# Will this change to a Trainium2 kernel pass its check?

The kernel runs 3 model parts in a row (gptneo, difft, gpt2xl) on the 8 cores of one Trainium2 chip. It is written with Tile and Bass and kept as a source tree under src/, which a build step joins into one file. The check builds it, runs it in the instruction-level simulator with the race detector on, and compares the outputs with a reference. The source before the change passes.

## The change

~~~diff
--- a/src/common/ctx.py
+++ b/src/common/ctx.py
@@ -1,7 +1,6 @@
 import concourse.bass as bass
 from src.common.arena import BANKS, Arena
 from src.common.exchange import Mesh
-from src.common.pipeline import Pipeline
 from src.common.stream import Stream
 from src.common.types import BF16, F32
 class Ctx:
@@ -18,7 +17,6 @@
         self.arena = Arena(stack.enter_context(tc.sbuf_pool(name="arena", bufs=1)), buffers, order)
         self.stream, self.mesh = Stream(self), Mesh(self)
         self.psum = {kind: stack.enter_context(tc.psum_pool(name=f"ps_{kind}", bufs=n)) for kind, n in BANKS.items()}
-        self.pipe = Pipeline(self)
     def mm(self, kind="mm"):
         return self.psum[kind].tile([128, 512], F32, name=f"bank_{kind}", tag=kind)
     def tp(self):
--- a/src/common/pipeline.py
+++ /dev/null
@@ -1,36 +0,0 @@
-from src.common.types import F32
-BANKS = 3
-class Pipeline:
-    def __init__(self, ctx):
-        self.ctx = ctx
-        self.full, self.act, self.dve = (ctx.tc.alloc_semaphore(f"pipe_{n}") for n in ("full", "act", "dve"))
-    def run(self, name, outs, ks, weight, moving, n, empty, tiles, engines="ad"):
-        ctx, ks, counts, last = self.ctx, list(ks), {"a": 0, "d": 0}, []
-        nc = ctx.nc
-        handles = {"a": (nc.scalar, self.act), "d": (nc.vector, self.dve)}
-        banks = [ctx.psum["mm"].tile([128, 512], F32, name="bank_mm", tag="mm") for _ in range(BANKS)]
-        written = [*(b[:] for b in banks), *tiles]
-        for k in ks:
-            moving(k)
-        done = {}
-        with ctx.tc.tile_critical(name=name, done=done):
-            for i, (m, rows) in enumerate(outs):
-                bank, by = banks[i % BANKS], engines[i % len(engines)]
-                if i >= BANKS:
-                    reader, count = last[i - BANKS]
-                    nc.tensor.wait_ge(handles[reader][1], count)
-                for k in ks:
-                    mm = nc.tensor.matmul(bank[0:rows, 0:n], lhsT=weight(k, m), rhs=moving(k), start=k == ks[0], stop=k == ks[-1])
-                mm.then_inc(self.full, 1)
-                engine, sem = handles[by]
-                engine.wait_ge(self.full, i + 1)
-                empty(engine, m, bank[0:rows, 0:n]).then_inc(sem, 1)
-                counts[by] += 1
-                last.append((by, counts[by]))
-            done[(self.full, len(outs))] = []
-            for by, count in counts.items():
-                if count:
-                    done[(handles[by][1], count)] = written
-def copy(engine, out, in_):
-    return engine.copy(out=out, in_=in_) if hasattr(engine, "activation") else engine.tensor_copy(out=out, in_=in_)
-
--- a/src/difft/ffn.py
+++ b/src/difft/ffn.py
@@ -1,6 +1,5 @@
 from src.common.evac import evac
 from src.common.matmul import weights_still
-from src.common.pipeline import copy
 from src.common.types import ACTF, ALU, BF16, F32
 from src.difft.config import HID, KD, KF, tokens
 def up(ctx, c):
@@ -24,12 +23,4 @@
         evac(ctx, sums.out(d), bank.rearrange("p (s n) -> p s n", s=8))
         sums.filled(d)
     yield from weights_still(ctx, [(d, 128) for d in range(KD)], range(KF), lambda k, d: ctx.dw["dn"](k)[:, d * 128 : (d + 1) * 128], lambda k: hid[:, k, :], n, done)
-def down_whole(ctx, c):
-    sums, hid = ctx.ex[f"d.d.{c}"], ctx.arena[f"d.hid.{c}"]
-    def empty(engine, d, bank):
-        return copy(engine, sums.out(d), bank.rearrange("p (s n) -> p s n", s=8))
-    for p in range(sums.pieces):
-        blocks, tile = sums.piece(p)
-        ctx.pipe.run(f"d_d_{c}_{p}", [(d, 128) for d in blocks], range(KF), lambda k, d: ctx.dw["dn"](k)[:, d * 128 : (d + 1) * 128], lambda k: hid[:, k, :], tokens(c), empty, [tile[:]])
-        sums.filled(blocks[-1])
 
--- a/src/difft/oproj.py
+++ b/src/difft/oproj.py
@@ -1,7 +1,6 @@
 from src.common.evac import evac
 from src.common.matmul import weights_still
 from src.common.norm import norm
-from src.common.pipeline import copy
 from src.common.types import BF16, F32
 from src.difft.config import CHUNKS, D, EPS, KD, OWN, first_slot, slots, tokens
 def project(ctx, c):
@@ -11,14 +10,6 @@
         evac(ctx, sums.out(d).rearrange("p s (g i) -> p g s i", g=g), bank.rearrange("p (g s i) -> p g s i", g=g, s=8))
         sums.filled(d)
     yield from weights_still(ctx, [(d, 128) for d in range(KD)], range(2), lambda h, d: ctx.dw["o"](h)[:, d * 128 : (d + 1) * 128], lambda h: mixT[:, h, :], n, done)
-def project_whole(ctx, c):
-    sums, mixT, g = ctx.ex[f"d.o.{c}"], ctx.arena[f"d.mixT.{c}"], len(CHUNKS[c])
-    def empty(engine, d, bank):
-        return copy(engine, sums.out(d).rearrange("p s (g i) -> p g s i", g=g), bank.rearrange("p (g s i) -> p g s i", g=g, s=8))
-    for p in range(sums.pieces):
-        blocks, tile = sums.piece(p)
-        ctx.pipe.run(f"d_o_{c}_{p}", [(d, 128) for d in blocks], range(2), lambda h, d: ctx.dw["o"](h)[:, d * 128 : (d + 1) * 128], lambda h: mixT[:, h, :], tokens(c), empty, [tile[:]])
-        sums.filled(blocks[-1])
 def middle(ctx, c):
     a, nc, n = ctx.arena, ctx.nc, slots(c)
     x1, y, s0 = a.new(f"d.x1.{c}", [128, KD, n], F32), a.new(f"d.yo.{c}", [128, KD, n], BF16), first_slot(c)
--- a/src/gpt2xl/ffn.py
+++ b/src/gpt2xl/ffn.py
@@ -1,4 +1,5 @@
 from src.common.evac import evac
+from src.common.matmul import weights_still
 from src.common.norm import blocks
 from src.common.transpose import turn
 from src.common.types import ACTF, BF16
@@ -7,11 +8,12 @@
 from src.gpt2xl.qkv import sequences
 def up(ctx):
     hid, w, outs = ctx.arena.new("x.hid", [128, KF, B], BF16), ctx.xw["up"], blocks(HID)
-    ctx.act_set, width = None, dict(outs)
-    def empty(_, f, bank):
+    width = dict(outs)
+    def done(f, bank):
         n = bank.shape[0]
-        return ctx.nc.scalar.activation(out=hid[0:n, f, :], in_=bank, func=ACTF.Gelu_apprx_tanh, bias=ctx.x("b_up", f)[0:n, :], scale=1.0)
-    ctx.pipe.run("x_up", outs, range(KD), lambda k, f: w(k)[:, f * 128 : f * 128 + width[f]], sequences(ctx.ex["x.h1"]), B, empty, [hid[:]], engines="a")
+        ctx.act_set = None
+        ctx.nc.scalar.activation(out=hid[0:n, f, :], in_=bank, func=ACTF.Gelu_apprx_tanh, bias=ctx.x("b_up", f)[0:n, :], scale=1.0)
+    yield from weights_still(ctx, outs, range(KD), lambda k, f: w(k)[:, f * 128 : f * 128 + width[f]], sequences(ctx.ex["x.h1"]), B, done)
 def down(ctx):
     w, hid, rows = ctx.xw["dn"], ctx.arena["x.hid"], dict(blocks(HID))
     yield from partial(ctx, "x.d", range(KF), lambda k, d, n: w(k)[:, d * 128 : d * 128 + n], lambda k: hid[0 : rows[k], k, :])
--- a/src/gptneo/oproj.py
+++ b/src/gptneo/oproj.py
@@ -1,7 +1,6 @@
 from src.common.evac import evac
 from src.common.matmul import weights_still
 from src.common.norm import mean_of, norm, spread
-from src.common.pipeline import copy
 from src.common.types import BF16, F32
 from src.gptneo.config import CHUNKS, D, EPS, HEADS, KD, OWN, slots, tokens
 def project(ctx, c):
@@ -11,21 +10,13 @@
         evac(ctx, sums.out(d).rearrange("p s (g i) -> p g s i", g=g), bank.rearrange("p (g s i) -> p g s i", g=g, s=8))
         sums.filled(d)
     yield from weights_still(ctx, [(d, 128) for d in range(KD)], range(HEADS), lambda h, d: ctx.gw["o"](h)[:, d * 128 : (d + 1) * 128], lambda h: mixT[:, h, :], n, done)
-def project_whole(ctx, c):
-    sums, mixT, g = ctx.ex[f"g.o.{c}"], ctx.arena[f"g.mixT.{c}"], len(CHUNKS[c])
-    def empty(engine, d, bank):
-        return copy(engine, sums.out(d).rearrange("p s (g i) -> p g s i", g=g), bank.rearrange("p (g s i) -> p g s i", g=g, s=8))
-    for p in range(sums.pieces):
-        blocks, tile = sums.piece(p)
-        ctx.pipe.run(f"g_o_{c}_{p}", [(d, 128) for d in blocks], range(HEADS), lambda h, d: ctx.gw["o"](h)[:, d * 128 : (d + 1) * 128], lambda h: mixT[:, h, :], tokens(c), empty, [tile[:]])
-        sums.filled(blocks[-1])
 def middle(ctx, c):
     a, nc, n = ctx.arena, ctx.nc, slots(c)
     x1, y = a.new(f"g.x1.{c}", [128, KD, n], F32), a.new(f"g.yo.{c}", [128, KD, n], BF16)
     yield from ctx.ex[f"g.o.{c}"].sums(y)
     own = slice(CHUNKS[c][0] * OWN, CHUNKS[c][0] * OWN + n)
     mean = mean_of(ctx, y, D, n, plus=a["g.xmean"][:, own])
-    nc.gpsimd.tensor_add(out=x1[:], in0=y[:], in1=a["g.xT"][:, :, own])
+    nc.vector.tensor_add(out=x1[:], in0=y[:], in1=a["g.xT"][:, :, own])
     yield from norm(ctx, ctx.ex[f"g.h1.{c}"], x1, D, n, EPS, ctx.g("g_m"), ctx.g("b_m"), mean)
     nc.gpsimd.tensor_add(out=x1[:], in0=x1[:], in1=spread(ctx.g("b_down"), n))
 
--- a/src/schedule.py
+++ b/src/schedule.py
@@ -37,7 +37,7 @@
 def g_ob(c):
     d_load.weights1(c)
     weave(g_attn.attention(c, "b"), (g_oproj.middle(c, "a"), 1, 1.3))
-    g_oproj.project_whole(c, "b")
+    run(g_oproj.project(c, "b"))
 def g_fa(c):
     weave(chain(g_ffn.up(c, "a"), g_ffn.down(c, "a")), (g_oproj.middle(c, "b"), 9, 2.5), (g_finish.sums(c, "a"), 28, 4))
 def g_ub(c):
@@ -64,7 +64,7 @@
     c.stores.append(("y0b", [y0, y1], sent, [token_tiles(c, 0, g_config.CHUNKS["b"], g_config.OWN), token_tiles(c, 1, d_config.CHUNKS["a"], d_config.OWN)]))
 def d_ab(c):
     x_load.weights_o(c)
-    d_oproj.project_whole(c, "b")
+    run(d_oproj.project(c, "b"))
 def x_a(c):
     weave(chain(x_attn.attention(c), x_oproj.project(c)), (d_oproj.middle(c, "b"), 8, 1.5))
 def d_ub(c):
@@ -74,11 +74,10 @@
     output.store(c, *c.stores.pop())
     weave(d_ffn.up(c, "b"), (x_oproj.middle(c), 3, 2))
 def d_db(c):
-    d_ffn.down_whole(c, "b")
+    run(d_ffn.down(c, "b"))
 def x_f(c):
     x_ffn.open_rows(c)
-    x_ffn.up(c)
-    weave(x_ffn.down(c), (d_finish.finish(c, "b"), 1, 4))
+    weave(chain(x_ffn.up(c), x_ffn.down(c)), (d_finish.finish(c, "b"), 8, 4))
 def end(c):
     y1 = Output(c, 1, "d.nat.b", d_config.slots("b"), d_config.D)
     run(y1.turn(c.arena["d.y.b"], y1.width))
~~~

## Review

The change removes the pipeline module and its hand-counted semaphores, returns four stages to weights_still, moves one addition in gptneo to the vector engine, and reweaves x_f. Which stages does src/schedule.py hold, and which weaves do they use?

~~~text
$ cat -n src/schedule.py | sed -n '1,80p'
1	from src.common import consts, output
2	from src.common.order import chain, lazily, part, run, weave
3	from src.common.output import Output, token_tiles
4	from src.common.shared import open_exchange
5	from src.difft import attn as d_attn, config as d_config, ffn as d_ffn, finish as d_finish, load as d_load, oproj as d_oproj, qkv as d_qkv
6	from src.gpt2xl import attn as x_attn, config as x_config, ffn as x_ffn, load as x_load, oproj as x_oproj, qkv as x_qkv
7	from src.gptneo import attn as g_attn, config as g_config, ffn as g_ffn, finish as g_finish, load as g_load, oproj as g_oproj, qkv as g_qkv
8	def start(c):
9	    g_load.rows(c)
10	    consts.make(c)
11	    g_load.columns(c)
12	    g_qkv.layer_norm(c)
13	    weights = g_load.weights1(c)
14	    run(part(weights, 4))
15	    g_load.more_columns(c)
16	    d_load.small(c)
17	    c.stream.gate(c.ex["g.h0.a"].exchange.got[1])
18	    run(weights)
19	    x_load.small(c)
20	    c.stream.gate(c.ex["g.h0.b"].exchange.got[1])
21	    c.down = g_load.weights_down(c)
22	    run(g_load.weights2(c), g_load.weights_up(c), part(c.down, 2))
23	def prepare(c):
24	    c.g.turn()
25	    yield True
26	    yield from g_load.residual(c)
27	    yield True
28	    d_load.work(c)
29	    yield True
30	    c.x.turn()
31	def g_qa(c):
32	    weave(g_qkv.qkv(c, "a"), (prepare(c), 4, 1))
33	def g_qb(c):
34	    weave(g_qkv.qkv(c, "b"), (chain(g_attn.attention(c, "a"), g_oproj.project(c, "a")), 1, 0.8))
35	    c.stream.gate(c.ex["g.o.a"].exchange.got[1])
36	    run(c.down)
37	def g_ob(c):
38	    d_load.weights1(c)
39	    weave(g_attn.attention(c, "b"), (g_oproj.middle(c, "a"), 1, 1.3))
40	    g_oproj.project_whole(c, "b")
41	def g_fa(c):
42	    weave(chain(g_ffn.up(c, "a"), g_ffn.down(c, "a")), (g_oproj.middle(c, "b"), 9, 2.5), (g_finish.sums(c, "a"), 28, 4))
43	def g_ub(c):
44	    y = Output(c, 0, "g.nat.a", g_config.slots("a"), g_config.D)
45	    weave(g_ffn.up(c, "b"), (chain(g_finish.finish(c, "a"), y.turn(c.arena["g.y.a"], y.width)), 4, 1), (d_qkv.qkv(c, "a"), 11, 1.2))
46	    c.stream.gate(c.ex["d.h0.a"].exchange.got[1])
47	    d_load.weights2(c)
48	    sent = output.send(c, "y0a", [y])
49	    c.stores = [("y0a", [y], sent, [token_tiles(c, 0, g_config.CHUNKS["a"], g_config.OWN)])]
50	def g_db(c):
51	    x_load.raw_keys(c)
52	    weave(g_ffn.down(c, "b"), (chain(d_attn.attention(c, "a"), d_oproj.project(c, "a")), 1, 0.9), (d_oproj.middle(c, "a"), 13, 1), (g_finish.sums(c, "b"), 13, 3))
53	    output.store(c, *c.stores.pop())
54	def d_fa(c):
55	    weave(chain(x_load.keys(c), d_ffn.up(c, "a"), d_ffn.down(c, "a")), (g_finish.finish(c, "b"), 6, 2))
56	    x_load.weights1(c)
57	    c.stream.gate(c.ex["d.h0.b"].exchange.got[1])
58	    x_load.values(c)
59	def d_qb(c):
60	    y0, y1 = Output(c, 0, "g.nat.b", g_config.slots("b"), g_config.D), Output(c, 1, "d.nat.a", d_config.slots("a"), d_config.D)
61	    main = chain(d_qkv.qkv(c, "b"), y0.turn(c.arena["g.y.b"], y0.width), lazily(lambda: y1.turn(c.arena["d.y.a"], y1.width)), x_qkv.qkv(c))
62	    weave(main, (chain(d_finish.finish(c, "a"), x_qkv.first_norm(c)), 8, 1), (d_attn.attention(c, "b"), 5, 2.5))
63	    sent = output.send(c, "y0b", [y0, y1])
64	    c.stores.append(("y0b", [y0, y1], sent, [token_tiles(c, 0, g_config.CHUNKS["b"], g_config.OWN), token_tiles(c, 1, d_config.CHUNKS["a"], d_config.OWN)]))
65	def d_ab(c):
66	    x_load.weights_o(c)
67	    d_oproj.project_whole(c, "b")
68	def x_a(c):
69	    weave(chain(x_attn.attention(c), x_oproj.project(c)), (d_oproj.middle(c, "b"), 8, 1.5))
70	def d_ub(c):
71	    c.stream.gate(c.ex["d.h1.b"].exchange.got[1])
72	    x_load.weights2(c)
73	    x_load.weights3(c)
74	    output.store(c, *c.stores.pop())
75	    weave(d_ffn.up(c, "b"), (x_oproj.middle(c), 3, 2))
76	def d_db(c):
77	    d_ffn.down_whole(c, "b")
78	def x_f(c):
79	    x_ffn.open_rows(c)
80	    x_ffn.up(c)
~~~

The lines gave the stage functions, with x_f calling x_ffn.up directly; the arena order was not shown there. How do chain, weave and run drive the generators, and what does the weave in x_f with start 8 mean?

~~~text
$ cat -n src/common/order.py | sed -n '1,70p'
1	def run(*stages):
2	    for stage in stages:
3	        for _ in stage:
4	            pass
5	def weave(main, *sides):
6	    due = [float(start) for _, start, _ in sides]
7	    open_ = [True] * len(sides)
8	    for unit, _ in enumerate(main, 1):
9	        for n, (stage, _, every) in enumerate(sides):
10	            while open_[n] and unit >= due[n]:
11	                open_[n] = next(stage, None) is not None
12	                due[n] += every
13	    for n, (stage, _, _) in enumerate(sides):
14	        if open_[n]:
15	            run(stage)
16	def chain(*stages):
17	    for stage in stages:
18	        yield from stage
19	def part(stage, units):
20	    for _ in range(units):
21	        if next(stage, None) is None:
22	            return
23	        yield True
24	def lazily(make):
25	    yield from make()
~~~

weave advances the main stage a unit, then every side that is due, and drains the rest at the end. Which banks, start and stop flags and yields does weights_still use, and when does it call done?

~~~text
$ cat -n src/common/matmul.py | sed -n '1,70p'
1	UNIT = 8
2	def weights_still(ctx, outs, ks, weight, moving, n, done, kind="mm", lead=0, pieces=1, unit=UNIT):
3	    count, ks = 0, list(ks)
4	    cut = len(ks) // pieces
5	    groups = [outs[:lead]] * bool(lead) + [[o] for o in outs[lead:]]
6	    for group in groups:
7	        banks = [ctx.mm(kind) for _ in group]
8	        for piece in range(pieces if len(group) > 1 else 1):
9	            part = ks[piece * cut : (piece + 1) * cut] if len(group) > 1 else ks
10	            for (m, rows), bank in zip(group, banks):
11	                for k in part:
12	                    ctx.nc.tensor.matmul(bank[0:rows, 0:n], lhsT=weight(k, m), rhs=moving(k), start=k == ks[0], stop=k == ks[-1])
13	                    count += 1
14	                    if k != ks[-1] and count % unit == 0:
15	                        yield True
16	                if part[-1] == ks[-1]:
17	                    done(m, bank[0:rows, 0:n])
18	                    if count % unit == 0:
19	                        yield True
20	def tokens_still(ctx, tokens, rows, ks, cols, weight, done):
21	    banks = {c: ctx.mm(kind) for c, _, kind in cols}
22	    for i, k in enumerate(ks):
23	        for c, width, _ in cols:
24	            ctx.nc.tensor.matmul(banks[c][0:rows, 0:width], lhsT=tokens(k), rhs=weight(k, c), start=i == 0, stop=i == len(ks) - 1)
25	        if i % 4 == 3 and i < len(ks) - 1:
26	            yield True
27	    for c, width, _ in cols:
28	        done(c, banks[c][0:rows, 0:width])
29	    yield True
~~~

With its default unit, weights_still yields after each 8th matmul, and it calls done after a block's last. What do open_rows, up and down of x_ffn touch?

~~~text
$ cat -n src/gpt2xl/ffn.py | sed -n '1,50p'
1	from src.common.evac import evac
2	from src.common.norm import blocks
3	from src.common.transpose import turn
4	from src.common.types import ACTF, BF16
5	from src.gpt2xl.config import B, D, HID, KD, KF, OWN, OWNERS
6	from src.gpt2xl.oproj import partial
7	from src.gpt2xl.qkv import sequences
8	def up(ctx):
9	    hid, w, outs = ctx.arena.new("x.hid", [128, KF, B], BF16), ctx.xw["up"], blocks(HID)
10	    ctx.act_set, width = None, dict(outs)
11	    def empty(_, f, bank):
12	        n = bank.shape[0]
13	        return ctx.nc.scalar.activation(out=hid[0:n, f, :], in_=bank, func=ACTF.Gelu_apprx_tanh, bias=ctx.x("b_up", f)[0:n, :], scale=1.0)
14	    ctx.pipe.run("x_up", outs, range(KD), lambda k, f: w(k)[:, f * 128 : f * 128 + width[f]], sequences(ctx.ex["x.h1"]), B, empty, [hid[:]], engines="a")
15	def down(ctx):
16	    w, hid, rows = ctx.xw["dn"], ctx.arena["x.hid"], dict(blocks(HID))
17	    yield from partial(ctx, "x.d", range(KF), lambda k, d, n: w(k)[:, d * 128 : d * 128 + n], lambda k: hid[0 : rows[k], k, :])
18	def open_rows(ctx):
19	    every = ctx.arena.new("x.all", [OWN, 8, D], BF16)
20	    ctx.ex["x.all"] = ctx.mesh.open("x.all", [every])
21	def finish(ctx):
22	    a, nc, n = ctx.arena, ctx.nc, OWN
23	    y, rows = a.new("x.y", [128, KD, n], BF16), a.new("x.rows", [n, D], BF16)
24	    yield from ctx.ex["x.d"].sums(y)
25	    nc.vector.tensor_add(out=y[:], in0=y[:], in1=a["x.x1"][:])
26	    for d0, d1 in ((0, 8), (8, 12)):
27	        evac(ctx, rows[:, d0 * 128 : d1 * 128].rearrange("p (b r) -> p b r", r=128), turn(ctx, [y[:, d, :] for d in range(d0, d1)], 128, n))
28	    evac(ctx, rows[:, 1536:D], turn(ctx, [y[0:64, 12, :]], 64, n)[:, 0, :])
29	    ctx.ex["x.all"].gather(0, rows[:])
30	def store(ctx):
31	    ctx.ex["x.all"].wait(ctx.nc.sync, 0)
32	    ctx.nc.sync.dma_start(out=ctx.outs[2].rearrange("(r j) d -> j r d", j=OWN), in_=ctx.arena["x.all"][:, 0:OWNERS, :])
~~~

open_rows allocates x.all in the arena, up allocates x.hid and now runs inside the main chain, and up reads the exchange x.h1 through sequences. Hazards to settle: arena overlap, exchange waits, engine order, PSUM banks. Next is the exchange side: which semaphores and queues do gather and wait use?

~~~text
$ cat -n src/common/exchange.py | sed -n '1,80p'
1	from contextlib import contextmanager
2	from src.common.types import GROUPS
3	STEPS, SENDS = 8, 14
4	class Exchange:
5	    def __init__(self, mesh, name, tiles):
6	        self.mesh, self.name, self.tiles, self.waited, self.arrived, self.got = mesh, name, tiles, False, {}, {}
7	        ctx = mesh.ctx
8	        self.ready = ctx.tc.alloc_semaphore(f"ready_{name}", fresh=True)
9	        with mesh.section(f"open_{name}", [t[:] for t in tiles]):
10	            signal = ctx.nc.gpsimd.remote_sem_update_broadcast(self.ready, mesh.signalled, release=[t[:] for t in tiles], bir_kernel_barrier=GROUPS if mesh.first else None)
11	        self.all_ready = signal.ins.remote_sem_inc()
12	        mesh.signals += signal.ins.local_sem_inc()
13	        mesh.first = False
14	    def _send(self, piece, send, **pattern):
15	        mesh, tile = self.mesh, self.tiles[piece]
16	        arrived = mesh.ctx.tc.alloc_semaphore(f"got_{self.name}_{piece}", fresh=True)
17	        slot = mesh.slot()
18	        local = mesh.sent[slot]
19	        with mesh.section(f"send_{self.name}_{piece}", [tile[:], send]):
20	            if not self.waited:
21	                mesh.ctx.nc.gpsimd.wait_ge(self.ready, self.all_ready)
22	            go = mesh.ctx.nc.gpsimd.remote_dma_broadcast_einops(tile[:], send, arrived, local, **pattern)
23	        self.waited, self.arrived[piece] = True, (arrived, go.ins.remote_sem_inc())
24	        self.got[piece] = self.arrived[piece]
25	        mesh.counts[slot] += go.ins.local_sem_inc()
26	        mesh.flying.append((mesh.phase, f"{self.name}_{piece}", local, mesh.counts[slot], send))
27	    def scatter(self, piece, send):
28	        self._send(piece, send, rearrange="R p S f -> S p R f")
29	    def gather(self, piece, send):
30	        self._send(piece, send, repeat="R p f -> S p R f")
31	    def wait(self, engine, piece):
32	        if piece in self.arrived:
33	            (sem, count), tile = self.arrived.pop(piece), self.tiles[piece][:]
34	            self.mesh.await_(engine, f"{self.name}_{piece}", sem, count, tile)
35	class Mesh:
36	    def __init__(self, ctx):
37	        self.ctx, self.first, self.count, self.phase, self.flying = ctx, True, 0, 0, []
38	        self.signals, self.signalled = 0, ctx.tc.alloc_semaphore("signalled")
39	        self.ring = [ctx.tc.alloc_semaphore(f"step_{i}") for i in range(STEPS)]
40	        self.sent, self.counts, self.sends = [ctx.tc.alloc_semaphore(f"sent_{i}") for i in range(SENDS)], [0] * SENDS, 0
41	    def _step(self):
42	        self.count += 1
43	        return self.ring[self.count % STEPS]
44	    def slot(self):
45	        self.sends += 1
46	        slot = self.sends % SENDS
47	        while any(f[2] is self.sent[slot] for f in self.flying):
48	            self.retire(1)
49	        return slot
50	    @contextmanager
51	    def section(self, name, tensors):
52	        step = self._step()
53	        with self.ctx.tc.tile_critical(name=name, done={(step, 1): tensors}):
54	            yield
55	            self.ctx.nc.gpsimd.nop().then_inc(step, 1)
56	    def await_(self, engine, name, sem, count, tensor):
57	        step = self._step()
58	        with self.ctx.tc.tile_critical(name=f"wait_{name}", done={(step, 1): [tensor]}):
59	            engine.clobber_nop([engine.lower_ap(tensor)])
60	            engine.wait_ge(sem, count).then_inc(step, 1)
61	    def retire(self, count):
62	        for _, name, sem, total, send in self.flying[:count]:
63	            self.await_(self.ctx.nc.gpsimd, f"sent_{name}", sem, total, send)
64	        del self.flying[:count]
65	    def next_phase(self):
66	        self.retire(sum(f[0] < self.phase for f in self.flying))
67	        self.phase += 1
68	    def close(self):
69	        self.retire(len(self.flying))
70	        with self.section("close", []):
71	            self.ctx.nc.gpsimd.wait_ge(self.signalled, self.signals)
72	    def open(self, name, tiles):
73	        return Exchange(self, name.replace(".", "_"), tiles)
~~~

Each mesh section increments one of eight ring semaphores, STEPS = 8, and passes it as done with count 1 to tile_critical. How do out, filled, piece and sums in the shared classes send the pieces, and which engine waits?

~~~text
$ cat -n src/common/shared.py | sed -n '1,80p'
1	from src.common.types import BF16
2	def _tiles(ctx, name, shape, pieces):
3	    size = 2
4	    for s in shape:
5	        size *= s
6	    return [ctx.arena.piece(name, p * size, [128, *shape], BF16) for p in range(pieces)]
7	class Gathered:
8	    def __init__(self, ctx, send, recv, k, n, pieces):
9	        self.ctx, self.pieces, self.per, self.n = ctx, pieces, k // pieces, n
10	        self.mine = _tiles(ctx, send, (self.per, n), pieces)
11	        self.all = _tiles(ctx, recv, (8, self.per * n), pieces)
12	        self.exchange = ctx.mesh.open(recv, self.all)
13	    def own(self, p):
14	        return self.mine[p]
15	    def span(self, p):
16	        return p * self.per, (p + 1) * self.per
17	    def send(self, p):
18	        self.exchange.gather(p, self.mine[p][:].rearrange("p k n -> p (k n)"))
19	    def received(self, p):
20	        self.exchange.wait(self.ctx.nc.vector, p)
21	        return self.all[p][:].rearrange("p r (k n) -> p r k n", n=self.n)
22	    def __call__(self, k):
23	        self.exchange.wait(self.ctx.nc.tensor, k // self.per)
24	        return self.all[k // self.per][:].rearrange("p r (k n) -> p r k n", n=self.n)[:, :, k % self.per, :]
25	class Summed:
26	    def __init__(self, ctx, send, recv, k, n, pieces):
27	        self.ctx, self.pieces, self.per, self.n = ctx, pieces, k // pieces, n
28	        self.parts = _tiles(ctx, send, (8, self.per, n), pieces)
29	        self.all = _tiles(ctx, recv, (8, self.per * n), pieces)
30	        self.exchange = ctx.mesh.open(recv, self.all)
31	    def out(self, d):
32	        return self.parts[d // self.per][:, :, d % self.per, :]
33	    def piece(self, p):
34	        return range(p * self.per, (p + 1) * self.per), self.parts[p]
35	    def filled(self, d):
36	        if d % self.per == self.per - 1:
37	            p = d // self.per
38	            self.exchange.scatter(p, self.parts[p][:].rearrange("p s d n -> p s (d n)"))
39	    def sums(self, y):
40	        for p in range(self.pieces):
41	            out = y[:, p * self.per : (p + 1) * self.per, :].rearrange("p k n -> p (k n)")
42	            self.exchange.wait(self.ctx.nc.vector, p)
43	            add, recv = self.ctx.nc.vector.tensor_add, self.all[p]
44	            add(out=recv[:, 0:4, :], in0=recv[:, 0:4, :], in1=recv[:, 4:8, :])
45	            add(out=recv[:, 0:2, :], in0=recv[:, 0:2, :], in1=recv[:, 2:4, :])
46	            add(out=out, in0=recv[:, 0, :], in1=recv[:, 1, :])
47	            if p < self.pieces - 1:
48	                yield True
49	KINDS = {"tokens": Gathered, "sums": Summed}
50	def open_exchange(ctx, name):
51	    kind, *plan = ctx.plans[name]
52	    ctx.ex[name] = KINDS[kind](ctx, *plan)
~~~

Summed.filled scatters a piece once its last block was copied, and vector waits in sums; Gathered waits on tensor in __call__ and on vector in received. Both tie the wait to the receive tile of the piece. In x_f the side is the difft finish. Which buffers, banks and waits does it use beside up and down?

~~~text
$ grep -rnE . src/difft/finish.py
1:from src.common.types import BF16
2:from src.difft.config import KD, slots
3:def finish(ctx, c):
4:    a, n = ctx.arena, slots(c)
5:    y = a.new(f"d.y.{c}", [128, KD, n], BF16)
6:    yield from ctx.ex[f"d.d.{c}"].sums(y)
7:    ctx.nc.vector.tensor_add(out=y[:], in0=y[:], in1=a[f"d.x1.{c}"][:])
~~~

finish takes no bank and works on the vector engine with sums and d.x1, so x_f gains no PSUM contention from it. What is the phase list after line 76, which exchanges does each phase open, and what does the end stage touch?

~~~text
$ cat -n src/schedule.py | sed -n '76,125p'
76	def d_db(c):
77	    d_ffn.down_whole(c, "b")
78	def x_f(c):
79	    x_ffn.open_rows(c)
80	    x_ffn.up(c)
81	    weave(x_ffn.down(c), (d_finish.finish(c, "b"), 1, 4))
82	def end(c):
83	    y1 = Output(c, 1, "d.nat.b", d_config.slots("b"), d_config.D)
84	    run(y1.turn(c.arena["d.y.b"], y1.width))
85	    sent = output.send(c, "y1b", [y1])
86	    run(x_ffn.finish(c))
87	    output.store(c, "y1b", [y1], sent, [token_tiles(c, 1, d_config.CHUNKS["b"], d_config.OWN)], strip=y1.width)
88	    x_ffn.store(c)
89	PHASES = [
90	    ("load", ("g.h0.a", "g.h0.b"), lambda c: start(c)),
91	    ("g.qa", (), lambda c: g_qa(c)),
92	    ("g.qb", ("g.o.a", "g.h1.a"), lambda c: g_qb(c)),
93	    ("g.ob", ("g.o.b",), lambda c: g_ob(c)),
94	    ("g.fa", ("g.h1.b", "g.d.a"), lambda c: g_fa(c)),
95	    ("g.ub", ("d.h0.a",), lambda c: g_ub(c)),
96	    ("g.db", ("g.d.b", "d.o.a", "d.h1.a"), lambda c: g_db(c)),
97	    ("d.fa", ("d.h0.b", "d.d.a"), lambda c: d_fa(c)),
98	    ("d.qb", ("x.h0",), lambda c: d_qb(c)),
99	    ("d.ab", ("d.o.b",), lambda c: d_ab(c)),
100	    ("x.a", ("d.h1.b", "x.o"), lambda c: x_a(c)),
101	    ("d.ub", ("x.h1", "d.d.b"), lambda c: d_ub(c)),
102	    ("d.db", ("x.d",), lambda c: d_db(c)),
103	    ("x.f", (), lambda c: x_f(c)),
104	    ("end", (), lambda c: end(c)),
105	]
106	ORDER = [name for name, _, _ in PHASES]
107	def trace(ctx):
108	    with ctx.tc.manual_schedule():
109	        for _, exchanges, phase in PHASES:
110	            for name in exchanges:
111	                open_exchange(ctx, name)
112	            phase(ctx)
113	            ctx.mesh.next_phase()
114	        ctx.mesh.close()
~~~

The phases run under manual_schedule, so the traced order is likely the engine order, and x.h1 and d.d.b are opened at d.ub, x.d at d.db, before x_f. Which spans does gpt2xl/config.py give x.hid, x.all and the x weights?

~~~text
$ grep -rnE . src/gpt2xl/config.py
1:B, D, E, PAST, HID, QKV = 48, 1600, 64, 128, 800, 256
2:KD, KF = -(-D // 128), -(-HID // 128)
3:EPS, SCALE = 1e-5, 0.125
4:KEYS, PITCH = PAST + 1, PAST + 2
5:GROUP, ZPITCH = 16, 16 * 34
6:STAGE, RUN = 8, 8
7:OWN, OWNERS = 8, 6
8:SLOTS = KD * OWN
9:BUFFERS = {
10:    "x.wqkv": (KD * 3 * QKV * 2, "d.fa", "x.a"),
11:    "x.wo": (2 * D * 2, "d.ab", "x.a"),
12:    "x.wup": (KD * HID * 2, "d.ub", "x.f"),
13:    "x.wdn": (KF * D * 2, "d.ub", "x.f"),
14:    "x.cols": (91 * 4, "g.qa", "end"),
15:    "x.cols.rows": (256, "load", "g.qa"),
16:    "x.mask": (4, "load", "x.a"),
17:    "x.kv": (B * 512, "g.db", "x.a"),
18:    "x.kT": (2 * B * PITCH * 2, "d.fa", "x.a"),
19:    "x.qz": (6 * ZPITCH * 2, "d.qb", "x.a"),
20:    "x.x3": (SLOTS * 2, "d.qb", "x.a"),
21:    "x.hs": (SLOTS * 2, "d.qb", "x.a"),
22:    "x.h": (8 * SLOTS * 2, "d.qb", "x.a"),
23:    "x.x3b": (SLOTS * 4, "d.qb", "d.ub"),
24:    "x.mean": (OWN * 4, "d.qb", "d.ub"),
25:    "x.qT": (2 * B * 4, "d.qb", "x.a"),
26:    "x.vT": (2 * B * 4, "d.qb", "x.a"),
27:    "x.mixT": (2 * B * 2, "x.a", "x.a"),
28:    "x.so": (8 * SLOTS * 2, "x.a", "d.ub"),
29:    "x.ro": (8 * SLOTS * 2, "x.a", "d.ub"),
30:    "x.yo": (SLOTS * 2, "d.ub", "d.ub"),
31:    "x.x1": (SLOTS * 4, "d.ub", "end"),
32:    "x.hs2": (SLOTS * 2, "d.ub", "x.f"),
33:    "x.h2": (8 * SLOTS * 2, "d.ub", "x.f"),
34:    "x.hid": (KF * B * 2, "x.f", "x.f"),
35:    "x.sd": (8 * SLOTS * 2, "d.db", "end"),
36:    "x.rd": (8 * SLOTS * 2, "d.db", "end"),
37:    "x.y": (SLOTS * 2, "end", "end"),
38:    "x.rows": (D * 2, "end", "end"),
39:    "x.all": (8 * D * 2, "x.f", "end"),
40:}
(48 lines in all)
~~~

x.hid lives in x.f, x.h2 and the up and down weights end at x.f, and x.sd and x.rd reach the end stage. Which spans cover d.x1.b, d.y.b and the buffers of d.d.b and d.o.b while scatter and sums use them?

~~~text
$ cat -n src/difft/config.py | sed -n '1,70p'
1	T, D, HID, E, VE = 512, 1536, 512, 96, 192
2	KD, KF = D // 128, HID // 128
3	EPS, SCALE, OUT_SCALE, LAM0 = 1e-5, 0.102062073, 0.4, 0.6
4	CHUNKS = {"a": (0,), "b": (1, 2, 3)}
5	OWN = 16
6	def tokens(c):
7	    return 128 * len(CHUNKS[c])
8	def slots(c):
9	    return OWN * len(CHUNKS[c])
10	def first_slot(c):
11	    return OWN if c == "a" else 0
12	_AT = {"a": dict(rd0="d.fa", h01="g.db", o1="d.fa", dn1="d.qb", mid1="d.fa", h0="g.ub", qkv="g.ub", att="g.db", o="g.db", mid="g.db", up="d.fa", dn="d.fa", fin="d.qb", out="d.qb", out1="d.ab"),
13	       "b": dict(rd0="d.ub", h01="d.qb", o1="x.a", dn1="x.f", mid1="d.ub", h0="d.fa", qkv="d.qb", att="d.qb", o="d.ab", mid="x.a", up="d.ub", dn="d.db", fin="x.f", out="end", out1="end")}
14	def _per_chunk(name, size, first, last):
15	    return {f"d.{name}.{c}": (size(c), _AT[c].get(first, first), _AT[c].get(last, last)) for c in CHUNKS}
16	BUFFERS = {
17	    "d.wqkv": (KD * 576 * 2, "g.ob", "d.qb"),
18	    "d.wo": (2 * D * 2, "g.ob", "d.ab"),
19	    "d.wgu": (KD * 2 * HID * 2, "g.ub", "d.ub"),
20	    "d.wdn": (KF * D * 2, "g.ub", "d.db"),
21	    "d.cols": (24 * 4, "g.qa", "x.a"),
22	    "d.cols.rows": (256, "load", "g.qa"),
23	    "d.raw": (768 + 384, "load", "g.qa"),
24	    "d.trig": (4 * 2 * 48 * 2, "load", "d.qb"),
25	    "d.gh": (VE * 4, "g.qa", "d.ab"),
26	    "d.cut": (4, "g.qa", "d.ab"),
27	    "d.kT": (2 * T * 2, "g.ub", "d.ab"),
28	    "d.v": (4 * VE * 2, "g.ub", "d.ab"),
29	    **_per_chunk("h0s", lambda c: KD * slots(c) * 2, "h0", "h01"),
30	    **_per_chunk("h0", lambda c: KD * tokens(c) * 2, "h0", "qkv"),
31	    **_per_chunk("h0n", lambda c: KD * tokens(c) * 2, "qkv", "qkv"),
32	    **_per_chunk("qT", lambda c: 2 * tokens(c) * 2, "qkv", "att"),
33	    **_per_chunk("mixT", lambda c: 2 * tokens(c) * 2, "att", "o"),
34	    **_per_chunk("so", lambda c: KD * tokens(c) * 2, "o", "o1"),
35	    **_per_chunk("ro", lambda c: KD * tokens(c) * 2, "o", "mid"),
36	    **_per_chunk("yo", lambda c: KD * slots(c) * 2, "mid", "mid"),
37	    **_per_chunk("x1", lambda c: KD * slots(c) * 4, "mid", "fin"),
38	    **_per_chunk("hs", lambda c: KD * slots(c) * 2, "mid", "mid1"),
39	    **_per_chunk("hag", lambda c: KD * tokens(c) * 2, "mid", "up"),
40	    **_per_chunk("hid", lambda c: KF * tokens(c) * 2, "up", "dn"),
41	    **_per_chunk("sd", lambda c: KD * tokens(c) * 2, "rd0", "dn1"),
42	    **_per_chunk("rd", lambda c: KD * tokens(c) * 2, "rd0", "fin"),
43	    **_per_chunk("y", lambda c: KD * slots(c) * 2, "fin", "end"),
44	    **_per_chunk("nat", lambda c: D * 2, "out", "out1"),
45	}
46	EXCHANGES = {}
47	for _c in CHUNKS:
48	    EXCHANGES[f"d.h0.{_c}"] = ("tokens", f"d.h0s.{_c}", f"d.h0.{_c}", KD, slots(_c), 2)
49	    EXCHANGES[f"d.o.{_c}"] = ("sums", f"d.so.{_c}", f"d.ro.{_c}", KD, slots(_c), 2)
50	    EXCHANGES[f"d.h1.{_c}"] = ("tokens", f"d.hs.{_c}", f"d.hag.{_c}", KD, slots(_c), 2)
51	    EXCHANGES[f"d.d.{_c}"] = ("sums", f"d.sd.{_c}", f"d.rd.{_c}", KD, slots(_c), 2)
52	_ALL = ("core_a", "core_b", "hbm")
53	SHARDS = {
54	    **{f"difft_w_{n}": (None, _ALL) for n in ("q", "k", "v", "mgate", "mup")},
55	    "difft_w_o": (_ALL, None),
56	    "difft_w_mdown": (_ALL, None),
57	}
~~~

d.sd.b and d.rd.b last until x.f, d.so.b until x.a, d.y.b from x.f to end, so the weave stays inside each span. d.wo and d.wdn end at d.ab and d.db, the stages that still read them. How long does partial hold a mm bank, and when does it scatter x.d?

~~~text
$ cat -n src/gpt2xl/oproj.py | sed -n '1,45p'
1	from src.common.evac import evac
2	from src.common.matmul import UNIT
3	from src.common.norm import blocks, mean_of, norm, spread
4	from src.common.types import BF16, F32
5	from src.gpt2xl.config import B, D, EPS, KD, OWN, OWNERS
6	def partial(ctx, name, ks, weight, moving):
7	    nc, count = ctx.nc, 0
8	    sums = ctx.ex[name]
9	    send = sums.parts[0]
10	    nc.vector.memset(send[:], 0.0)
11	    for part in (range(0, 10), range(10, KD)):
12	        bank = ctx.mm()
13	        view = bank[:, 0 : len(part) * B].rearrange("p (d b) -> p d b", b=B)
14	        for n, (d, rows) in enumerate(x for x in blocks(D) if x[0] in part):
15	            for i, k in enumerate(ks):
16	                nc.tensor.matmul(view[0:rows, n, :], lhsT=weight(k, d, rows), rhs=moving(k), start=i == 0, stop=i == len(ks) - 1)
17	                count += 1
18	                if count % UNIT == 0:
19	                    yield True
20	        full = [d for d in part if d < D // 128]
21	        out = send[:, 0:OWNERS, :, :].rearrange("p s d j -> p d s j")
22	        view = view.rearrange("p d (s j) -> p d s j", j=OWN)
23	        evac(ctx, out[:, full[0] : full[-1] + 1, :, :], view[:, 0 : len(full), :, :])
24	        if part[-1] == KD - 1:
25	            evac(ctx, out[0:64, KD - 1, :, :], view[0:64, len(full), :, :])
26	    sums.filled(KD - 1)
27	def project(ctx):
28	    w, mixT = ctx.xw["o"], ctx.arena["x.mixT"]
29	    yield from partial(ctx, "x.o", range(2), lambda k, d, rows: w(k)[:, d * 128 : d * 128 + rows], lambda k: mixT[:, k, :])
30	def middle(ctx):
31	    a, nc, n = ctx.arena, ctx.nc, OWN
32	    x1, y = a.new("x.x1", [128, KD, n], F32), a.new("x.yo", [128, KD, n], BF16)
33	    h = ctx.ex["x.h1"]
34	    nc.gpsimd.memset(h.own(0)[:, KD - 1, :], 0.0)
35	    yield from ctx.ex["x.o"].sums(y)
36	    mean = mean_of(ctx, y, D, n, plus=a["x.mean"][:])
37	    nc.vector.tensor_add(out=x1[:], in0=y[:], in1=a["x.x3b"][:])
38	    yield from norm(ctx, h, x1, D, n, EPS, ctx.x("g_m"), ctx.x("b_m"), mean)
39	    nc.vector.tensor_add(out=x1[:], in0=x1[:], in1=spread(ctx.x("b_down"), n))
~~~

partial takes one mm bank at a time, evacuates it before the next and scatters x.d once, after both, so no bank is held across another's rotation in x_f. Does any file of src outside the diff still name the pipeline module, ctx.pipe or the removed functions?

~~~text
$ grep -rnE 'pipe\b|pipeline|Pipeline|_whole|\.piece\(|import copy|manual_schedule' src
src/gptneo/attn.py:2:from src.common.softmax import add_mask, exp_rows, pipeline
src/gptneo/attn.py:36:    yield from pipeline(units, (scores, 0), (turn_probs, 2), (mix, 3))
src/gptneo/oproj.py:4:from src.common.pipeline import copy
src/gptneo/oproj.py:14:def project_whole(ctx, c):
src/gptneo/oproj.py:19:        blocks, tile = sums.piece(p)
src/gptneo/oproj.py:20:        ctx.pipe.run(f"g_o_{c}_{p}", [(d, 128) for d in blocks], range(HEADS), lambda h, d: ctx.gw["o"](h)[:, d * 128 : (d + 1) * 128], lambda h: mixT[:, h, :], tokens(c), empty, [tile[:]])
src/schedule.py:40:    g_oproj.project_whole(c, "b")
src/schedule.py:67:    d_oproj.project_whole(c, "b")
src/schedule.py:77:    d_ffn.down_whole(c, "b")
src/schedule.py:108:    with ctx.tc.manual_schedule():
src/common/ctx.py:4:from src.common.pipeline import Pipeline
src/common/ctx.py:21:        self.pipe = Pipeline(self)
src/common/arena.py:52:        return self.piece(name, at, shape, dtype)
src/common/stream.py:31:            self.tiles.append(ctx.arena.piece(name, at, [part, n, cols], dtype))
src/common/shared.py:6:    return [ctx.arena.piece(name, p * size, [128, *shape], BF16) for p in range(pieces)]
src/common/softmax.py:15:def pipeline(units, *phases):
src/common/pipeline.py:3:class Pipeline:
src/difft/attn.py:3:from src.common.softmax import add_mask, exp_rows, pipeline
src/difft/attn.py:40:    yield from pipeline(list(enumerate(CHUNKS[c])), (scores, 0), (turn_probs, 2), (mix, 3), (turn_mix, 5))
src/difft/ffn.py:3:from src.common.pipeline import copy
src/difft/ffn.py:27:def down_whole(ctx, c):
src/difft/ffn.py:32:        blocks, tile = sums.piece(p)
src/difft/ffn.py:33:        ctx.pipe.run(f"d_d_{c}_{p}", [(d, 128) for d in blocks], range(KF), lambda k, d: ctx.dw["dn"](k)[:, d * 128 : (d + 1) * 128], lambda k: hid[:, k, :], tokens(c), empty, [tile[:]])
src/difft/load.py:25:    lam, raw = arena.piece("d.raw", 0, [128, 4, 96], BF16), arena.piece("d.raw", 768, [128, VE], BF16)
src/difft/oproj.py:4:from src.common.pipeline import copy
src/difft/oproj.py:14:def project_whole(ctx, c):
src/difft/oproj.py:19:        blocks, tile = sums.piece(p)
src/difft/oproj.py:20:        ctx.pipe.run(f"d_o_{c}_{p}", [(d, 128) for d in blocks], range(2), lambda h, d: ctx.dw["o"](h)[:, d * 128 : (d + 1) * 128], lambda h: mixT[:, h, :], tokens(c), empty, [tile[:]])
src/gpt2xl/ffn.py:14:    ctx.pipe.run("x_up", outs, range(KD), lambda k, f: w(k)[:, f * 128 : f * 128 + width[f]], sequences(ctx.ex["x.h1"]), B, empty, [hid[:]], engines="a")
src/gpt2xl/load.py:35:        raw = ctx.arena.piece("x.kv", b * 512, [128, 4, RUN * 64], BF16)
~~~

The grep showed every user of the Pipeline class, ctx.pipe and the _whole functions inside files that the diff edits; the pipeline in softmax.py is a different function. Hazards on waits, banks, arena spans and exchange order were followed; rotation and manual_schedule semantics stay unread and are weighed as open. Does the changed kernel pass the check?

## Verdict

1. The change replaces hand-counted PE, scalar and vector sections with weights_still, moves one gptneo addition to vector and weaves x_ffn.up with the difft finish.
2. Banks: pipeline.py took three mm banks and waited on counts before overwriting. weights_still (matmul.py 7-17) takes one bank per block from the same pool and evacuates it in done. finish.py takes no bank; partial (gpt2xl/oproj.py 12-25) holds one at a time. A slot cycle in x_f is unlikely; the pool's rotation code was not read.
3. Sends: done copies block d, then shared.py 35-38 scatters after the piece's last block, so the scatter follows the copies.
4. Remote waits: x.h1 and d.d.b are opened at d.ub and sent before x_f; for them exchange.py 31-34 waits once per piece, on tensor or vector. These waits trail sends traced earlier, so a cycle is unlikely; manual_schedule's own rules were not read.
5. Memory: x.hid, d.y.b, d.sd.b, d.rd.b and x.h2 cover x.f; d.wo and d.wdn last through their stages.
6. The addition on vector keeps its operands.
7. Weightiest is the wait order in x_f, which likely holds.

Forecast: passes.

## The check

~~~text
tile_stack_gptneo_difft_gpt2xl.py: 39 modules, 1437 lines
Relative error of output 0 in the simulator: 4.757e-03
Relative error of output 1 in the simulator: 6.747e-03
Relative error of output 2 in the simulator: 8.115e-03
1 passed
~~~

## What the pass rests on

The check passed, with output errors of 4.757e-03, 6.747e-03 and 8.115e-03. The wait for the remote x.h1 data, now met inside weights_still, is a candidate for what the pass rests on. Which doc lines name the race detector?

~~~text
$ grep -rnE 'race detector|RaceCondition|detect_race|race_detect' docs
(library or docs, not printed)
~~~

Which lines of src read or change an exchange's arrived record, so that removing one wait touches nothing else?

~~~text
$ grep -rnE 'arrived|\.got\[|x\.h1|def sequences|rows =' src
src/gptneo/qkv.py:42:            rows = turn(ctx, [vT[:, j * 128 : (j + 1) * 128] for j in range(g)], 128, 128)
src/schedule.py:17:    c.stream.gate(c.ex["g.h0.a"].exchange.got[1])
src/schedule.py:20:    c.stream.gate(c.ex["g.h0.b"].exchange.got[1])
src/schedule.py:35:    c.stream.gate(c.ex["g.o.a"].exchange.got[1])
src/schedule.py:46:    c.stream.gate(c.ex["d.h0.a"].exchange.got[1])
src/schedule.py:57:    c.stream.gate(c.ex["d.h0.b"].exchange.got[1])
src/schedule.py:71:    c.stream.gate(c.ex["d.h1.b"].exchange.got[1])
src/schedule.py:100:    ("d.ub", ("x.h1", "d.d.b"), lambda c: d_ub(c)),
src/common/rank0.py:14:    arrived = mesh.ctx.tc.alloc_semaphore(f"rank0_{name}", fresh=True)
src/common/rank0.py:21:                nc.gpsimd.remote_dma(recv[rank, :, :], rows, arrived, local, pid=target.pnc, routing_id=target.rid, dma_engine_mask=engines)
src/common/rank0.py:23:    return arrived, CORES * ENGINES * len(blocks)
src/common/output.py:9:        self.rows = ctx.arena.new(name, [n, width], BF16)
src/common/vectors.py:5:        rows = sum(-(-v.shape[0] // 128) for _, v in vectors)
src/common/vectors.py:19:        self.rows = rows
src/common/vectors.py:21:        ctx, rows = self.ctx, self.rows
src/common/exchange.py:6:        self.mesh, self.name, self.tiles, self.waited, self.arrived, self.got = mesh, name, tiles, False, {}, {}
src/common/exchange.py:16:        arrived = mesh.ctx.tc.alloc_semaphore(f"got_{self.name}_{piece}", fresh=True)
src/common/exchange.py:22:            go = mesh.ctx.nc.gpsimd.remote_dma_broadcast_einops(tile[:], send, arrived, local, **pattern)
src/common/exchange.py:23:        self.waited, self.arrived[piece] = True, (arrived, go.ins.remote_sem_inc())
src/common/exchange.py:24:        self.got[piece] = self.arrived[piece]
src/common/exchange.py:32:        if piece in self.arrived:
src/common/exchange.py:33:            (sem, count), tile = self.arrived.pop(piece), self.tiles[piece][:]
src/difft/qkv.py:26:    rows = a.new(f"d.h0n.{c}", [128, KD, tokens(c)], BF16)
src/gpt2xl/config.py:44:    "x.h1": ("tokens", "x.hs2", "x.h2", KD, OWN, 1),
src/gpt2xl/ffn.py:16:    yield from weights_still(ctx, outs, range(KD), lambda k, f: w(k)[:, f * 128 : f * 128 + width[f]], sequences(ctx.ex["x.h1"]), B, done)
src/gpt2xl/ffn.py:18:    w, hid, rows = ctx.xw["dn"], ctx.arena["x.hid"], dict(blocks(HID))
src/gpt2xl/ffn.py:25:    y, rows = a.new("x.y", [128, KD, n], BF16), a.new("x.rows", [n, D], BF16)
src/gpt2xl/qkv.py:19:def sequences(gathered):
src/gpt2xl/qkv.py:20:    rows = dict(blocks(D))
src/gpt2xl/oproj.py:33:    h = ctx.ex["x.h1"]
~~~

x.h1 has one piece (config.py line 44), and exchange.py lines 23 and 32 to 33 record and pop arrived while got is kept apart. Which exact lines does up hold now?

~~~text
$ cat -n src/gpt2xl/ffn.py | sed -n '8,19p'
8	from src.gpt2xl.qkv import sequences
9	def up(ctx):
10	    hid, w, outs = ctx.arena.new("x.hid", [128, KF, B], BF16), ctx.xw["up"], blocks(HID)
11	    width = dict(outs)
12	    def done(f, bank):
13	        n = bank.shape[0]
14	        ctx.act_set = None
15	        ctx.nc.scalar.activation(out=hid[0:n, f, :], in_=bank, func=ACTF.Gelu_apprx_tanh, bias=ctx.x("b_up", f)[0:n, :], scale=1.0)
16	    yield from weights_still(ctx, outs, range(KD), lambda k, f: w(k)[:, f * 128 : f * 128 + width[f]], sequences(ctx.ex["x.h1"]), B, done)
17	def down(ctx):
18	    w, hid, rows = ctx.xw["dn"], ctx.arena["x.hid"], dict(blocks(HID))
19	    yield from partial(ctx, "x.d", range(KF), lambda k, d, n: w(k)[:, d * 128 : d * 128 + n], lambda k: hid[0 : rows[k], k, :])
~~~

up has one line, width = dict(outs), after which a clear of the arrival record can stand; Exchange.wait then finds no piece and emits no wait on tensor. Does the kernel still pass when the matmuls of up read x.h1 without the arrival wait?

The matmuls of x_ffn.up read rows of x.h1 that the cores send into x.h2. The wait that Gathered.__call__ puts on tensor at the first matmul in weights_still is the order with those remote writes. With the arrival record cleared, Exchange.wait emits nothing, so this wait no longer stands between the remote writes and the matmul. The data likely arrives in time, because the matmuls of d_db lie between, so the race detector should report the unordered remote write and matmul read.

~~~diff
--- a/src/gpt2xl/ffn.py
+++ b/src/gpt2xl/ffn.py
@@ -9,6 +9,7 @@
 def up(ctx):
     hid, w, outs = ctx.arena.new("x.hid", [128, KF, B], BF16), ctx.xw["up"], blocks(HID)
     width = dict(outs)
+    ctx.ex["x.h1"].exchange.arrived.clear()
     def done(f, bank):
         n = bank.shape[0]
         ctx.act_set = None
~~~

The build should succeed, and the simulator run should stop with a RaceCondition between a remote DMA write into x_h2 and a tensor matmul of x_ffn.up that reads it, matmul.py line 12.

~~~text
tile_stack_gptneo_difft_gpt2xl.py: 39 modules, 1438 lines
E   concourse.bass_interp.WorkerRaceCondition: Worker process crashed during simulation: 1 (exit code 1), 2 (exit code 1), 4 (exit code 1), 5 (exit code 1), 6 (exit code 1), 7 (exit code 1), 8 (exit code 1)
E   Worker 1 raised bass_rust.RaceCondition: Multi-core race on x_h2_0_6680: prior op issued by core 0, current op issued by core 0 (detected on core 0)
E   READ(x_h2_0_6680) without proper synchronization with prior op WRITE(x_h2_0_6680) that updates got_x_h2_0 to 2, but this READ only waited on got_x_h2_0 >= 0.
E   Prior Instruction I-6877 :  PL RemoteDMABroadcastHostgenTriggerAnt wait:S[DVE_88]>=331 out=[dt.bfloat16@x_h2_0_6680_set:[[832, 128], [1, 832]]] in=[dt.bfloat16@x_hs2_0_6679_set:[[104, 128], [1, 104]]] contiguous_bytes=208 remote_sem=199 remote_sem_name=got_x_h2_0 local_sem_update=SyncUpdate(sync_type='semaphore', id=135, ant_name='sent_9', update_mode='sem-add-imm', update_value=16, update_reg=None) src_stride_d=0 src_stride_i=262144 src_stride_j=0 dst_stride_s=208 dst_stride_i=262144 dst_stride_j=0 dim_i=128 dim_j=1 dst_shared=False cce=0 cce_dtype=0 replica_group_size=8 port_peer_only=False  layer=timed_kernel
E   Current Instruction I-7066 :  PE Matmult wait:S[DVE_88]>=339 out=[dt.float32@bank_mm_7065_set:[[512, 128], [1, 48]]] in=[dt.bfloat16@x_h2_0_6680_set:[[832, 128], [104, 6], [1, 8]], dt.bfloat16@x_wup_0_6695_set:[[5600, 128], [1, 128]]] start_tensor_calc=True stop_tensor_calc=False tile_size=(128, 128) tile_position=(0, 0) ldweights=False  layer=timed_kernel
E   Prior WRITE AP: PhysicalAccessPattern(ap=[[832, 128], [1, 104]], offset=0, dtype=dt.bfloat16, dynamic_ap_info=None, memref='x_h2_0_6680', memsetref='x_h2_0_6680_set', shape_register=None, bass_ap=None)
E   Current READ AP: PhysicalAccessPattern(ap=[[832, 128], [104, 6], [1, 8]], offset=0, dtype=dt.bfloat16, dynamic_ap_info=None, memref='x_h2_0_6680', memsetref='x_h2_0_6680_set', shape_register=None, bass_ap=None)
E   Shadow view of prior WRITE:2996
E   Shadow view of current READ:3021
E   Prior Instruction Traceback:
E     File "test_sim_stack_gptneo_difft_gpt2xl.py", line 1161, in test_tile_stack_gptneo_difft_gpt2xl
E       _rtest()
E     File "test_sim_stack_gptneo_difft_gpt2xl.py", line 867, in test_tile_stack_gptneo_difft_gpt2xl
E       _ret = tile_stack_gptneo_difft_gpt2xl_kernel(tc, ins, outs)
E     File "src/main.py:16, in tile_stack_gptneo_difft_gpt2xl_kernel
E       schedule__trace(ctx)
E     File "src/schedule.py:111, in schedule__trace
E       phase(ctx)
E     File "src/schedule.py:100, in <lambda>
E       ("d.ub", ("x.h1", "d.d.b"), lambda c: schedule__d_ub(c)),
E     File "src/schedule.py:75, in schedule__d_ub
E       common_order__weave(difft_ffn__up(c, "b"), (gpt2xl_oproj__middle(c), 3, 2))
E     File "src/common/order.py:11, in common_order__weave
E       open_[n] = next(stage, None) is not None
E     File "src/gpt2xl/oproj.py:38, in gpt2xl_oproj__middle
E       yield from common_norm__norm(ctx, h, x1, gpt2xl_config__D, n, gpt2xl_config__EPS, ctx.x("g_m"), ctx.x("b_m"), mean)
E     File "src/common/norm.py:51, in common_norm__norm
E       out.send(piece)
E     File "src/common/shared.py:18, in send
E       self.exchange.gather(p, self.mine[p][:].rearrange("p k n -> p (k n)"))
E     File "src/common/exchange.py:30, in gather
E       self._send(piece, send, repeat="R p f -> S p R f")
E     File "src/common/exchange.py:22, in _send
E       go = mesh.ctx.nc.gpsimd.remote_dma_broadcast_einops(tile[:], send, arrived, local, **pattern)
E     File "concourse/bass.py", line 830, in remote_dma_broadcast_einops
E   Current Instruction Traceback:
E     File "test_sim_stack_gptneo_difft_gpt2xl.py", line 1161, in test_tile_stack_gptneo_difft_gpt2xl
E       _rtest()
E     File "test_sim_stack_gptneo_difft_gpt2xl.py", line 867, in test_tile_stack_gptneo_difft_gpt2xl
...
E     File "src/common/matmul.py:12, in common_matmul__weights_still
E       ctx.nc.tensor.matmul(bank[0:rows, 0:n], lhsT=weight(k, m), rhs=moving(k), start=k == ks[0], stop=k == ks[-1])
E   caused by RuntimeError: in instruction I-7066: OpDebugInfo(OpDebugInfoData { op_name: None, tensorizer_id: None, filename: Some("tile_stack_gptneo_difft_gpt2xl.py"), lineno: Some(611), bass_funcname: Some("common_matmul__weights_still"), kernel_name: Some("test_tile_stack_gptneo_difft_gpt2xl:timed_kernel"), 
E   (The other workers' errors are in this exception's `raised`, and on stderr.)
1 failed
~~~

## Why

In the removed Pipeline.run, moving(k) was called ahead of the section with the matmuls; in the changed x_ffn.up, weights_still calls it in building each matmul's operands. For x.h1, Gathered.__call__ in src/common/shared.py then calls Exchange.wait, which puts one wait on tensor for the single piece and pops its record. The changed kernel passed. With that record cleared in up, the run stopped with RaceCondition: the matmul at src/common/matmul.py line 12 read x_h2_0 having waited only on got_x_h2_0 >= 0, while the send's write updates it to 2. The runs do not isolate bank rotation, the scatters or the addition moved to vector.

In these runs, up's matmuls held with the arrival wait that moving(k) puts ahead of their read of x_h2, and raced once it was taken away.

Read before the verdict: src/schedule.py:1-80, src/common/order.py:1-70, src/common/matmul.py:1-70, src/gpt2xl/ffn.py:1-50, src/common/exchange.py:1-80, src/common/shared.py:1-80, src/schedule.py:76-125, src/difft/config.py:1-70, src/gpt2xl/oproj.py:1-45.
